# Will this change to a Trainium2 kernel pass its check?

The kernel runs 4 model parts in a row (lintf, samvit, mingru, tinystar) on the 8 cores of one Trainium2 chip. It is written with Tile and Bass and kept as a source tree under src/, which a build step joins into one file. The check builds it, runs it in the instruction-level simulator with the race detector on, and compares the outputs with a reference. The source before the change passes.

## The change

~~~diff
--- a/src/common/arena.py
+++ b/src/common/arena.py
@@ -7,7 +7,7 @@
     "w2": 61440,
     "w3": 11264,
     "w4": 27648,
-    "recv": 17408,
+    "recv": 17664,
     "act": 22528,
 }
 START = {}
--- a/src/common/norm.py
+++ b/src/common/norm.py
@@ -12,8 +12,8 @@
 def centred_halves(p, out, pair, mean, root, shift, mark):
     rows = out.shape[0]
     low = p.dve.after(mark).tensor_scalar(out[:, 0:512], pair[:, 0, :], mean[:rows, 0:1], root[:rows, :], ALU.subtract, ALU.mult)
-    m = p.pool.after(mark).tensor_tensor(shift[:rows, :], mean[:rows, 0:1], root[:rows, :], ALU.mult)
-    m = p.pool.after(m).tensor_scalar(shift[:rows, :], shift[:rows, :], -1.0, None, ALU.mult)
+    m = p.act.after(mark).activation(shift[:rows, :], mean[:rows, 0:1], FN.Identity, scale=root[:rows, :])
+    m = p.act.after(m).activation(shift[:rows, :], shift[:rows, :], FN.Identity, scale=-1.0)
     high = p.act.after(m).activation(out[:, 512:768], pair[:, 1, 0:256], FN.Identity, bias=shift[:rows, :], scale=root[:rows, :])
     return [low, high]
 def mean_square(p, x, junk, total, root, eps, ready):
--- a/src/common/thin.py
+++ b/src/common/thin.py
@@ -1,15 +1,15 @@
-def turned_product(p, bank, w, steps, rows, tiles, ready=None):
+def turned_product(p, bank, w, steps, rows, tiles, ready=None, onto=False):
     for i, (k, x, *marks) in enumerate(steps):
         for j in range(tiles):
             last = i == len(steps) - 1 and j == tiles - 1
-            lane = p.pe.after(ready, marks, bank.free)
+            lane = p.pe.after(ready, marks, None if onto else bank.free)
             m = (lane if last else lane.quiet).matmul(
                 bank.ap[:, j * rows : (j + 1) * rows], w[:, k, j * 128 : j * 128 + 128], x,
-                start=i == 0 and j == 0, stop=last, skip_group_check=True)
+                start=i == 0 and j == 0 and not onto, stop=last, skip_group_check=True)
     return m
-def add_rows(p, outs, src, mark):
+def add_rows(p, outs, src, mark, fresh=()):
     for j, out in enumerate(outs):
         lane = p.pe.after(mark)
-        m = (lane if j == len(outs) - 1 else lane.quiet).matmul(out, src[:, j, :], p.t("ident"), start=False, stop=True, skip_group_check=True)
+        m = (lane if j == len(outs) - 1 else lane.quiet).matmul(out, src[:, j, :], p.t("ident"), start=j in fresh, stop=True, skip_group_check=True)
     return m
 
--- a/src/lintf/attend.py
+++ b/src/lintf/attend.py
@@ -5,12 +5,12 @@
 from src.common.vectors import FOUR, columns
 from src.common.warm import spin
 from src.lintf import config as C
-ALL, ALL_128 = slice(0, 512), slice(0, 128)
+ALL = slice(0, 512)
 def norm(p):
     t, cols = p.t, p.t("l.cols")
     root = statistics(p, t("l.x"), [ALL], t("stat"), t("mean"), t("root")[:, 0:1], C.EPS, p.stream.mark("l.x"))
     xn = centred(p, t("l.xn"), t("l.x"), t("mean"), t("root")[:, 0:1], root)
-    ready = columns(p, cols, [(t("l.wide"), FOUR), (t("l.tall"), [ALL_128])], 7, p.stream.mark("l.vec"), p.act)
+    ready = columns(p, cols[:, 0:8], [(t("l.wide_a"), FOUR)], 7, p.stream.mark("l.wide_a"), p.act)
     low, high = turn(p, t("l.xn"), (0, 1), (FOUR[0:2], FOUR[2:4]), xn)
     marks = []
     for lane, bank, turned, first in ((p.dve, 0, low, 0), (p.act, 1, high, 2)):
@@ -18,18 +18,18 @@
         for n in range(2):
             k = first + n
             m = scaled(p, lane, t("l.hT")[:, k, :], src[:, n * 128 : n * 128 + 128],
-                       C.column(cols, k, C.GAIN_A), C.column(cols, k, C.BIAS_A), [turned, ready])
+                       C.column(cols, C.NORM_A, k, C.GAIN), C.column(cols, C.NORM_A, k, C.BIAS), [turned, ready])
         p.bank[bank].free = m
         marks.append(m)
     return marks
 def keys_values(p, hT):
     t, rows = p.t, p.t("l.rows")
     ones = p.pool.memset(t("l.v")[:, :, 64:65], 1.0)
-    biases = [p.ident_ready, p.stream.mark("l.rows")]
-    spin(p, 6, 3)
+    bias = lambda row: (*bias_row(p, rows, row, ALL, 128), p.stream.mark("l.rows"))
+    spin(p, 6, 2)
     kb, vb = p.bank[2], p.bank[3]
-    k = chain(p, kb.ap, rows_by(t("l.hT"), t("l.wk"), ALL) + [bias_row(p, rows, C.ROW_K, ALL, 128)], [hT, biases, p.stream.mark("l.wk")])
-    v = chain(p, vb.ap, rows_by(t("l.hT"), t("l.wv"), ALL) + [bias_row(p, rows, C.ROW_V, ALL, 128)], [p.stream.mark("l.wv")])
+    k = chain(p, kb.ap, rows_by(t("l.hT"), t("l.wk"), ALL) + [bias(C.ROW_K)], [hT, p.stream.mark("l.wk")])
+    v = chain(p, vb.ap, rows_by(t("l.hT"), t("l.wv"), ALL) + [bias(C.ROW_V)], [p.stream.mark("l.wv")])
     k = elu1(p, t("l.k"), kb, t("l.low"), t("l.exp"), k)
     v = p.act.after(v).copy(t("l.v")[:, :, 0:64], vb.ap.rearrange("p (h f) -> p h f", h=8))
     vb.free = v
--- a/src/lintf/config.py
+++ b/src/lintf/config.py
@@ -1,10 +1,11 @@
 EPS = 1e-5
 FLOOR = 1e-6
-GAIN_A, BIAS_A, GAIN_M, BIAS_M = range(4)
-BIAS_UP = 16
+GAIN, BIAS = range(2)
+NORM_A, NORM_M, BIAS_UP = 0, 8, 16
 ROW_K, ROW_V, ROW_Q, ROW_O, ROW_DOWN = range(5)
-WIDE = ("g_a", "b_a", "g_m", "b_m")
+WIDE_A, WIDE_M = ("g_a", "b_a"), ("g_m", "b_m")
 ROWS = ("b_k", "b_v", "b_q", "b_o", "b_mdown")
-def column(cols, tile, row):
-    return cols[:, 4 * tile + row : 4 * tile + row + 1]
+def column(cols, norm, tile, row):
+    at = norm + 2 * tile + row
+    return cols[:, at : at + 1]
 
--- a/src/lintf/loads.py
+++ b/src/lintf/loads.py
@@ -4,17 +4,20 @@
 def batches(p):
     i, t = (lambda n: p.ins["lintf_" + n]), p.t
     w = lambda name, src: Batch("l." + name, [(t("l." + name), tiled(i(src)))])
+    rows = wide_loads([i(n) for n in C.ROWS], t("l.rows"))
     out = [
         Batch("l.x", [(t("l.x"), i("x"))]),
-        Batch("l.vec", wide_loads([i(n) for n in C.WIDE], t("l.wide")) + tall_loads([i("b_mup")], t("l.tall")), "scalar"),
-        Batch("l.rows", wide_loads([i(n) for n in C.ROWS], t("l.rows")), "scalar"),
+        Batch("l.wide_a", wide_loads([i(n) for n in C.WIDE_A], t("l.wide_a")), "scalar"),
+        Batch("l.rows", rows[:3], "scalar"),
         w("wk", "w_k"),
         w("wv", "w_v"),
         w("wq", "w_q"),
         w("wo", "w_o"),
     ]
     up, down = tiled(i("w_mup")), i("w_mdown").rearrange("(k p) n -> p k n", p=128)
-    out += [Batch(f"l.up{k}", [(t("l.up")[:, k, :], up[:, k, :])]) for k in range(4)]
+    ups = [Batch(f"l.up{k}", [(t("l.up")[:, k, :], up[:, k, :])]) for k in range(4)]
+    vec = wide_loads([i(n) for n in C.WIDE_M], t("l.wide_m")) + tall_loads([i("b_mup")], t("l.tall"))
+    out += [ups[0], Batch("l.vec", vec), Batch("l.rows2", rows[3:]), *ups[1:]]
     out += [Batch(f"l.down{c}", [(t("l.down")[:, 8 * c : 8 * c + 8, :], down[:, 8 * c : 8 * c + 8, :])]) for c in range(2)]
     return out
 
--- a/src/lintf/mix.py
+++ b/src/lintf/mix.py
@@ -2,7 +2,7 @@
 from src.common.isa import ALU
 from src.common.mm import bias_col, bias_row, chain, cols_by, rows_by
 from src.common.turn import bf16, turn
-from src.common.vectors import FOUR
+from src.common.vectors import FOUR, columns
 from src.common.warm import spin
 from src.lintf import config as C
 ALL = slice(0, 512)
@@ -16,7 +16,10 @@
     return elu1(p, t("l.qT").rearrange("p j r -> p (j r)"), bank, t("l.low"), t("l.exp"), m, k)
 def residual(p):
     t = p.t
-    return chain(p, p.bank[RESIDUAL].ap, [(t("ident"), t("l.x")), bias_row(p, t("l.rows"), C.ROW_O, ALL, 128)], p.bank[RESIDUAL].free, part="first")
+    parts = [(t("l.wide_m"), FOUR), (t("l.tall"), [slice(0, 128)])]
+    columns(p, t("l.cols")[:, 8:32], parts, 0, p.stream.mark("l.vec"), p.act)
+    bias = bias_row(p, t("l.rows"), C.ROW_O, ALL, 128)
+    return chain(p, p.bank[RESIDUAL].ap, [(t("ident"), t("l.x")), bias], [p.bank[RESIDUAL].free, p.stream.mark("l.rows2")], part="first")
 def summed(p, states):
     t, bank = p.t, p.bank[6]
     out = bank.ap[:, 0:260]
@@ -43,10 +46,11 @@
     b = p.act.after(high).copy(t("l.mT")[:, 2:4, :], src(3))
     p.bank[2].free, p.bank[3].free = a, b
     return [a, b]
-def stage(p, k, states):
+def stage(p, k, states, idle):
     q = queries(p, k)
     residual(p)
-    spin(p, 4, 7)
+    idle(p)
+    spin(p, 4, 3)
     state = summed(p, states)
     mT = ratio(p, q, state)
     return chain(p, p.bank[RESIDUAL].ap, rows_by(p.t("l.mT"), p.t("l.wo"), ALL), [mT, p.stream.mark("l.wo")], part="next")
--- a/src/lintf/mlp.py
+++ b/src/lintf/mlp.py
@@ -18,7 +18,7 @@
         for n in range(2):
             k = first + n
             m = scaled(p, lane, t("l.h2T")[:, k, :], bf16(p.bank[b])[:, n * 128 : n * 128 + 128],
-                       C.column(cols, k, C.GAIN_M), C.column(cols, k, C.BIAS_M), turned)
+                       C.column(cols, C.NORM_M, k, C.GAIN), C.column(cols, C.NORM_M, k, C.BIAS), turned)
         p.bank[b].free = m
         marks.append(m)
     return marks
--- a/src/lintf/plan.py
+++ b/src/lintf/plan.py
@@ -3,11 +3,12 @@
 A, M = "l_attend", "l_mlp"
 PLAN = [
     *pack("const", 1024, (A, M), [
-        ("l.wide", (4, 512), BF16),
+        ("l.wide_a", (2, 512), BF16),
         ("l.tall", (16, 128), BF16),
         ("l.cols", (128, 32), F32),
         ("l.rows", (5, 512), BF16),
     ]),
+    *pack("recv", 16640, (A, M), [("l.wide_m", (2, 512), BF16)]),
     *pack("w1", 0, (A, M), [
         ("l.wk", (128, 4, 512), BF16),
         ("l.wv", (128, 4, 512), BF16),
--- a/src/mingru/scan.py
+++ b/src/mingru/scan.py
@@ -2,10 +2,9 @@
 from src.common.mm import chain
 from src.common.vectors import columns
 from src.mingru import config as C
-def prepare(p):
+def ahead(p):
     t = p.t
-    p.act.engine.preload_act_table(FN.Silu)
-    m = columns(p, t("m.cols")[:, 0:2], [(t("m.vec"), [slice(0, 128)])], 7, None, p.act)
+    m = columns(p, t("m.cols")[:, 0:2], [(t("m.vec"), [slice(0, 128)])], 2, p.stream.mark("m.vec"), p.act)
     p.pool.after(m).tensor_scalar(t("m.cols")[:, 2:3], t("m.cols")[:, 1:2], C.SHIFT, 0.5, ALU.add, ALU.mult)
 def stage(p, pieces):
     t, cols = p.t, p.t("m.cols")
--- a/src/samvit/attend.py
+++ b/src/samvit/attend.py
@@ -8,11 +8,12 @@
 from src.samvit import config as C
 EVEN, ODD = 5, 6
 Q_BANKS, K_BANKS = (2, 3, 7), (0, 1, 2)
+def ahead(p):
+    parts = [(p.t("s.wide"), JOINED), (p.t("s.wide"), SIX), (p.t("s.tall"), [slice(0, 128)])]
+    columns(p, p.t("s.cols"), parts, 1, p.stream.mark("s.vec"), p.act)
 def prepare(p):
     t = p.t
     p.act.engine.preload_act_table(FN.Exp)
-    parts = [(t("s.wide"), JOINED), (t("s.wide"), SIX), (t("s.tall"), [slice(0, 128)])]
-    p.cols_s = columns(p, t("s.cols"), parts, 7, None, p.act)
     p.dve.tensor_scalar(t("s.half")[:2, :], t("s.rows")[:2, :], 0.5, None, ALU.mult)
     for par, b in enumerate((EVEN, ODD)):
         chain(p, p.bank[b].ap[:, 0:384], [(t("flip"), t("s.hank")[:, par::2, :])], part="first")
@@ -23,13 +24,12 @@
     spin(p, 4, 2, m)
     root = statistics(p, x, C.CHUNKS, t("stat"), t("mean"), t("root")[:, 0:1], C.EPS, m)
     xn = centred(p, t("s.xn")[:, 0:512], x, t("mean"), t("root")[:, 0:1], root)
-    turned = turn(p, t("s.xn")[:, 0:512], (0, 1), (REPEATED[0:3], REPEATED[3:6]), xn)
+    turned = turn(p, t("s.xn")[:, 0:512], (1, 0), (REPEATED[4:6], REPEATED[0:4]), xn)[::-1]
     marks = []
-    for lane, bank in ((p.dve, 0), (p.act, 1)):
-        for n in range(3):
-            i = 3 * bank + n
+    for lane, bank, tiles in ((p.dve, 0, range(0, 4)), (p.act, 1, range(4, 6))):
+        for n, i in enumerate(tiles):
             m = scaled(p, lane, t("s.hT")[:, i, :], bf16(p.bank[bank])[:, n * 128 : n * 128 + 128],
-                       C.column(cols, C.TILES_A, i, C.GAIN_A), C.column(cols, C.TILES_A, i, C.BIAS_A), [turned[bank], p.cols_s])
+                       C.column(cols, C.TILES_A, i, C.GAIN_A), C.column(cols, C.TILES_A, i, C.BIAS_A), turned[bank])
         p.bank[bank].free = m
         marks.append(m)
     return marks
--- a/src/samvit/mlp.py
+++ b/src/samvit/mlp.py
@@ -27,11 +27,10 @@
     row = p.pairs[RESIDUAL][:, :, :].rearrange("p a f -> p (a f)")[:, 0:768]
     root = statistics(p, row, C.COLS, t("stat"), t("mean"), t("root")[:, 0:1], C.EPS, x1)
     xn = centred_halves(p, t("s.xn"), p.pairs[RESIDUAL][:, :, :], t("mean"), t("root")[:, 0:1], t("root")[:, 1:2], root)
-    turned = turn(p, t("s.xn"), (0, 6), (SIX[0:3], SIX[3:6]), xn)
+    turned = turn(p, t("s.xn"), (6, 0), (SIX[4:6], SIX[0:4]), xn)
     marks = []
-    for lane, bank, m0, first in ((p.dve, 0, turned[0], 0), (p.act, 6, turned[1], 3)):
-        for n in range(3):
-            k = first + n
+    for lane, bank, m0, tiles in ((p.dve, 0, turned[1], range(0, 4)), (p.act, 6, turned[0], range(4, 6))):
+        for n, k in enumerate(tiles):
             m = scaled(p, lane, t("s.h2T")[:, k, :], bf16(p.bank[bank])[:, n * 128 : n * 128 + 128],
                        C.column(cols, C.TILES_M, k, C.GAIN_M), C.column(cols, C.TILES_M, k, C.BIAS_M), m0)
         p.bank[bank].free = m
--- a/src/samvit/scores.py
+++ b/src/samvit/scores.py
@@ -41,8 +41,10 @@
     raw = [scores(p, par, qk) for par in range(2)]
     spin(p, 4, 6)
     raised = [softmax(p, par, raw[par]) for par in range(2)]
-    turned = [mixed(p, par, normalise(p, par, raised[par]), v) for par in range(2)]
-    spin(p, 4, 2)
+    turned = [mixed(p, 0, normalise(p, 0, raised[0]), v)]
+    spin(p, 4, 3)
+    turned.append(mixed(p, 1, normalise(p, 1, raised[1]), v))
+    spin(p, 4, 3)
     for par in range(2):
         for j in range(3):
             lane = p.pe.after(turned[par], v, p.bank[MIX].free)
--- a/src/schedule.py
+++ b/src/schedule.py
@@ -1,5 +1,6 @@
 from contextlib import ExitStack
 from src.common import consts, exchange, outputs, slots, warm
+from src.common.isa import ALU, FN
 from src.common.program import Program
 from src.lintf import attend as l_attend
 from src.lintf import loads as l_loads
@@ -31,6 +32,11 @@
     p.stream.add_first(first[:2] + m_own[:1] + [vec])
     for batches in (first[2:], second, m_own[1:], [kn], m_late, t_first, [vn], t_late):
         p.stream.add(batches)
+def ahead(p):
+    s_attend.ahead(p)
+    m_scan.ahead(p)
+    t_query.ahead(p)
+    p.dve.after(p.stream.mark("t.vec")).tensor_scalar(p.t("t.eighth"), p.t("t.rows")[0:2, :], 0.125, None, ALU.mult)
 def run(tc, ins, outs):
     with ExitStack() as stack, tc.manual_schedule():
         p = Program(tc, ins, outs, PLAN, stack)
@@ -48,7 +54,7 @@
             k, mine = l_attend.stage(p)
             states = exchange.gather(p, "states", t("l.states"), t("l.mine").rearrange("p j f -> p (j f)"), mine)
             p.stream.through("l.down1", after=states.here)
-            y = l_mlp.stage(p, l_mix.stage(p, k, states))
+            y = l_mlp.stage(p, l_mix.stage(p, k, states, ahead))
             warm.spin(p, 0, 10)
             rows = exchange.swap(p, "rows", t("l.pair")[:, 0, :], t("l.pair")[:, 1, :], y)
             p.stream.through("s.far", after=rows.here)
@@ -64,12 +70,12 @@
             halves = exchange.scatter(p, "halves", t("s.halves"), t("s.part"), part, "R (m S j) c -> S (R m j) c", m=4, j=4)
             p.stream.through("m.gate", after=halves.here)
         with p.section("mingru"):
-            m_scan.prepare(p)
-            t_keys.turn(p, range(0, 12), (4, 5, 6, 7), t_keys.double(p))
+            p.act.engine.preload_act_table(FN.Silu)
             piece, y1 = m_windows.stage(p, None)
             pieces = exchange.gather(p, "pieces", t("m.pieces"), t("m.piece").rearrange("p k r -> p (k r)"), piece)
             p.stream.through("m.up", after=pieces.here)
-            warm.spin(p, 1, 18)
+            t_keys.turn(p, range(0, 12), (4, 5, 6, 7), t_keys.double(p))
+            warm.spin(p, 1, 7)
             g = m_scan.stage(p, pieces)
             trail = exchange.scatter(p, "trail", t("m.gT"), t("m.g"), g)
             p.stream.through("m.down", after=trail.here)
--- a/src/tinystar/attend.py
+++ b/src/tinystar/attend.py
@@ -53,7 +53,7 @@
         k = (lane if g == 2 else lane.quiet).transpose(dst[:, 128 * g : 128 * g + 128], t("t.mix")[:, g, :], t("ident"))
     by_seq = dst.rearrange("p (b r) -> p b r", r=C.PAD)
     for par in range(2):
-        d = p.dve.after(k).tensor_copy(t("t.mT")[64 * par : 64 * par + 64, :, :].rearrange("p j b -> p b j"), by_seq[:, :, 6 * par : 6 * par + 6])
+        d = p.dve.after(k).tensor_copy(t("t.mT")[64 * par : 64 * par + 64, :, :], by_seq[:, :, 6 * par : 6 * par + 6].rearrange("p b j -> p j b"))
     bank.free = d
     return d
 def stage(p, q, k, v):
@@ -62,14 +62,14 @@
     new = new_values(p, v)
     tops = [highest(p, g, raw[g]) for g in groups]
     marks = [raised(p, g, tops[g]) for g in groups]
-    v = keep_values(p, new)
+    values_ = [keep_values(p, new[0])]
     by_keys = [weights(p, 0, marks[0])]
+    values_.append(keep_values(p, new[1]))
     for g in groups:
         if g < 2:
             by_keys.append(weights(p, g + 1, marks[g + 1]))
-        else:
-            early(p)
-        m = values(p, g, by_keys[g], v)
+        m = values(p, g, by_keys[g], values_)
+    early(p)
     d = p.dve.after(marks[-1]).tensor_reduce(p.t("t.inv"), p.t("t.tot"), X, ALU.add)
     return collected(p, m, p.dve.after(d).reciprocal(p.t("t.inv"), p.t("t.inv")))
 
--- a/src/tinystar/mlp.py
+++ b/src/tinystar/mlp.py
@@ -9,16 +9,15 @@
 from src.tinystar.query import affine, turned
 def project(p, mT):
     t = p.t
-    m = turned_product(p, p.bank[1], t("t.wo"), [(k, t("t.mT")[:, k, :]) for k in range(6)], B, 6, [mT, p.stream.mark("t.wo")])
+    m = turned_product(p, p.bank[1], t("t.wo"), [(k, t("t.mT")[:, k, :]) for k in range(6)], B, 6, [mT, p.stream.mark("t.wo")], onto=True)
     m = p.dve.after(m).tensor_copy(t("t.yT"), p.bank[1].ap[:, 0 : 6 * B].rearrange("p (k r) -> p k r", k=6))
     low, high = banks(p, B)
     outs = [low[:, j * 128 : j * 128 + 128] for j in range(4)] + [high[:, j * 128 : j * 128 + 128] for j in range(2)]
-    x1 = add_rows(p, outs, t("t.yT"), m)
+    x1 = add_rows(p, outs, t("t.yT"), [m, p.bank[4].free, p.bank[5].free], fresh=(0, 4))
     row = p.pairs[PAIR][:B, :, :].rearrange("p a f -> p (a f)")[:, 0:768]
     root = statistics(p, row, C.COLS, t("stat"), t("mean"), t("root")[:, 0:1], C.EPS, x1)
     xn = centred_halves(p, t("t.xn"), p.pairs[PAIR][:B, :, :], t("mean"), t("root")[:, 0:1], t("root")[:, 1:2], root)
     m, src = turned(p, t("t.xn"), SIX, 2, xn)
-    p.dve.tensor_scalar(t("t.eighth"), t("t.rows")[0:2, :], 0.125, None, ALU.mult)
     h2 = affine(p, t("t.h2T"), src, C.TILES_M, C.GAIN_M, C.BIAS_M, m)
     p.act.engine.preload_act_table(FN.Gelu_apprx_tanh)
     p.bank[4].free = p.bank[5].free = p.act.after(xn).copy(t("t.x1"), row)
--- a/src/tinystar/query.py
+++ b/src/tinystar/query.py
@@ -3,16 +3,17 @@
 from src.common.norm import centred, statistics
 from src.common.turn import bf16
 from src.common.vectors import JOINED, REPEATED, SIX, columns
-from src.common.warm import spin
 from src.tinystar import config as C
 B = C.SEQS
-def prepare(p):
+def ahead(p):
     t, pool = p.t, p.pool
     parts = [(t("t.wide"), JOINED), (t("t.wide"), SIX), (t("t.tall"), [slice(0, 128)])]
-    p.cols_t = columns(p, t("t.cols"), parts, 7, None, p.act)
+    columns(p, t("t.cols"), parts, 3, p.stream.mark("t.vec"), p.act)
     pool.tensor_copy(t("t.swap")[:, 0:64], t("ident")[:, 64:128])
     pool.tensor_copy(t("t.swap")[:, 64:128], t("ident")[:, 0:64])
-    pool.tensor_copy(t("t.sel"), t("t.pick"))
+    pool.after(p.stream.mark("t.vec")).tensor_copy(t("t.sel"), t("t.pick"))
+def prepare(p):
+    pool, t = p.pool, p.t
     p.act.engine.preload_act_table(FN.Exp)
     p.zeros = [pool.memset(t("t.qq"), 0.0), pool.memset(t("t.pr")[:, :, 1, 320:384], 0.0)]
 def affine(p, out, src, tiles, gain, bias, mark):
@@ -31,13 +32,11 @@
     x = t("m.y2")[:B, :]
     root = statistics(p, x, C.CHUNKS, t("stat"), t("mean"), t("root")[:, 0:1], C.EPS, None)
     xn = centred(p, t("t.xn")[:, 0:512], x, t("mean"), t("root")[:, 0:1], root)
-    spin(p, 6, 4)
     m, src = turned(p, t("t.xn")[:, 0:512], REPEATED, 0, xn)
-    hT = affine(p, t("t.hT"), src, C.TILES_A, C.GAIN_A, C.BIAS_A, [m, p.cols_t])
+    hT = affine(p, t("t.hT"), src, C.TILES_A, C.GAIN_A, C.BIAS_A, m)
     p.bank[0].free = hT
     p.doubled = p.dve.tensor_copy(t("t.wk")[:, :, 1, :], t("t.wk")[:, :, 0, :])
     p.stream.through("t.down", after=hT)
-    spin(p, 6, 1)
     q, qb = None, p.bank[1]
     for j in range(6):
         q = chain(p, qb.ap[:, j * B : j * B + B], cols_by(t("t.hT"), t("t.wq"), slice(j * 128, j * 128 + 128)), hT)
@@ -75,10 +74,10 @@
             m = (lane if b == seqs[-1] else lane.quiet).matmul(out, t("ident")[:B, b : b + 1], t("t.vnew"), start=True, stop=True)
         marks.append((bank, seqs, m))
     return marks
-def keep_values(p, marks):
-    for bank, seqs, m in marks:
-        src = p.bank[bank].ap[64:65, 0 : 64 * len(seqs)].rearrange("p (b e) -> p b e", e=64)
-        dst = p.t("t.vn")[64:65, seqs[0] : seqs[-1] + 1, 5, :]
-        p.bank[bank].free = p.act.after(m, p.stream.mark("t.vn")).copy(dst, src)
-    return [p.bank[bank].free for bank, _, _ in marks]
+def keep_values(p, part):
+    bank, seqs, m = part
+    src = p.bank[bank].ap[64:65, 0 : 64 * len(seqs)].rearrange("p (b e) -> p b e", e=64)
+    dst = p.t("t.vn")[64:65, seqs[0] : seqs[-1] + 1, 5, :]
+    p.bank[bank].free = p.dve.after(m, p.stream.mark("t.vn")).tensor_copy(dst, src)
+    return p.bank[bank].free
 
--- a/src/tinystar/residual.py
+++ b/src/tinystar/residual.py
@@ -1,12 +1,18 @@
-from src.common.mm import bias_row, chain
+from src.common.mm import bias_col
 from src.tinystar import config as C
 B = C.SEQS
-PAIR = 2
+PAIR, TURNED = 2, 1
+TILES = [slice(j * 128, j * 128 + 128) for j in (0, 1, 2, 3, 0, 1)]
 def banks(p, rows):
     return [p.pairs[PAIR][:rows, 0, :], p.pairs[PAIR][:rows, 1, 0:256]]
 def early(p):
-    t = p.t
-    for c, out in enumerate(banks(p, B)):
-        steps = [(t("ident")[:B, :B], t("m.y2")[:B, C.CHUNKS[c]]), bias_row(p, t("t.rows"), C.ROW_O, C.COLS[c], B)]
-        chain(p, out, steps, [p.bank[4].free, p.bank[5].free], part="first")
+    t, bank = p.t, p.bank[TURNED]
+    for j, cols in enumerate(TILES):
+        out = bank.ap[:, j * B : (j + 1) * B]
+        bias = bias_col(p, t("t.rows"), C.ROW_O, slice(j * 128, j * 128 + 128), B)
+        for a, b in ((t("m.y2")[:B, cols], t("ident")[:B, :B]), bias):
+            lane = p.pe.after(bank.free)
+            start = j == 0 and b is not bias[1]
+            m = (lane if j == 5 and b is bias[1] else lane.quiet).matmul(out, a, b, start=start, stop=True, skip_group_check=True)
+    return m
 
~~~

## Review

The diff adds ahead() to src/schedule.py and hands it to l_mix.stage, so vector columns of later sections are now built during the lintf section. Which batches does the stream carry, in which order, and where do the stream.through points stand relative to the lintf stage?

~~~text
$ cat -n src/schedule.py | sed -n '1,80p'
1	from contextlib import ExitStack
2	from src.common import consts, exchange, outputs, slots, warm
3	from src.common.program import Program
4	from src.lintf import attend as l_attend
5	from src.lintf import loads as l_loads
6	from src.lintf import mix as l_mix
7	from src.lintf import mlp as l_mlp
8	from src.lintf import plan as l_plan
9	from src.mingru import loads as m_loads
10	from src.mingru import mlp as m_mlp
11	from src.mingru import plan as m_plan
12	from src.mingru import scan as m_scan
13	from src.mingru import windows as m_windows
14	from src.samvit import attend as s_attend
15	from src.samvit import loads as s_loads
16	from src.samvit import mlp as s_mlp
17	from src.samvit import plan as s_plan
18	from src.samvit import scores as s_scores
19	from src.tinystar import attend as t_attend
20	from src.tinystar import keys as t_keys
21	from src.tinystar import loads as t_loads
22	from src.tinystar import mlp as t_mlp
23	from src.tinystar import plan as t_plan
24	from src.tinystar import query as t_query
25	from src.tinystar import total as t_total
26	PLAN = [*consts.PLAN, *slots.PLAN, *l_plan.PLAN, *s_plan.PLAN, *m_plan.PLAN, *t_plan.PLAN]
27	def fill(p, core):
28	    first, second = s_loads.batches(p, core)
29	    m_own, m_late = m_loads.batches(p)
30	    vec, kn, vn, t_first, t_late = t_loads.batches(p, core)
31	    p.stream.add_first(first[:2] + m_own[:1] + [vec])
32	    for batches in (first[2:], second, m_own[1:], [kn], m_late, t_first, [vn], t_late):
33	        p.stream.add(batches)
34	def run(tc, ins, outs):
35	    with ExitStack() as stack, tc.manual_schedule():
36	        p = Program(tc, ins, outs, PLAN, stack)
37	        t, nc = p.t, p.nc
38	        p.stream.add(l_loads.batches(p))
39	        side = nc.vector.snap(nc.vector.partition_id() // 4)
40	        p.gathered = slots.gathered(p)
41	        with p.section("lintf"):
42	            p.stream.through("l.up0")
43	            core = nc.sync.partition_id()
44	            fill(p, core)
45	            p.stream.through("t.vec")
46	            consts.make(p)
47	            nc.gpsimd.remote_dma_hostgen_rebase()
48	            k, mine = l_attend.stage(p)
49	            states = exchange.gather(p, "states", t("l.states"), t("l.mine").rearrange("p j f -> p (j f)"), mine)
50	            p.stream.through("l.down1", after=states.here)
51	            y = l_mlp.stage(p, l_mix.stage(p, k, states))
52	            warm.spin(p, 0, 10)
53	            rows = exchange.swap(p, "rows", t("l.pair")[:, 0, :], t("l.pair")[:, 1, :], y)
54	            p.stream.through("s.far", after=rows.here)
55	        with p.section("samvit"):
56	            s_attend.prepare(p)
57	            qk, v = s_attend.stage(p, side)
58	            m_windows.prepare(p)
59	            mT = s_scores.stage(p, qk, v)
60	            heads = exchange.swap(p, "heads", t("s.other"), t("s.mT").rearrange("p j r -> p (j r)"), mT)
61	            p.stream.through("s.down1", after=heads.here)
62	            s_mlp.early(p, mT)
63	            part = s_mlp.stage(p, heads)
64	            halves = exchange.scatter(p, "halves", t("s.halves"), t("s.part"), part, "R (m S j) c -> S (R m j) c", m=4, j=4)
65	            p.stream.through("m.gate", after=halves.here)
66	        with p.section("mingru"):
67	            m_scan.prepare(p)
68	            t_keys.turn(p, range(0, 12), (4, 5, 6, 7), t_keys.double(p))
69	            piece, y1 = m_windows.stage(p, None)
70	            pieces = exchange.gather(p, "pieces", t("m.pieces"), t("m.piece").rearrange("p k r -> p (k r)"), piece)
71	            p.stream.through("m.up", after=pieces.here)
72	            warm.spin(p, 1, 18)
73	            g = m_scan.stage(p, pieces)
74	            trail = exchange.scatter(p, "trail", t("m.gT"), t("m.g"), g)
75	            p.stream.through("m.down", after=trail.here)
76	            m_mlp.early(p)
77	            warm.spin(p, 1, 12)
78	            m_mlp.stage(p, trail)
79	            exchange.to_first(p, "outs", [(p.gathered["y0"], t("l.pair")[:, 1, :]), (p.gathered["y1"], t("m.y1"))], y1)
80	        with p.section("tinystar"):
~~~

src/schedule.py lines 22 to 33 and 38 to 50 show add, add_first, then through t.vec before l_attend.stage and through l.down1 after states.here. The tile-level consequences are not shown there. How does Stream order batches, count their semaphores and build mark, and on which queue does a batch go?

~~~text
$ cat -n src/common/stream.py | sed -n '1,80p'
1	from src.common.lanes import Mark
2	RING = 24
3	class Batch:
4	    def __init__(self, name, loads, queue="sync"):
5	        self.name, self.loads, self.queue = name, loads, queue
6	class Stream:
7	    def __init__(self, program):
8	        self.nc = program.nc
9	        self.ring = [program.tc.alloc_semaphore(f"load{i}") for i in range(RING)]
10	        self.order, self.issued = [], 0
11	        self.begin()
12	    def begin(self):
13	        self.count, self.live, self.done = [0] * RING, {}, []
14	    def add(self, batches):
15	        self.order += batches
16	    def add_first(self, batches):
17	        self.order[:0] = batches
18	    def through(self, name, after=None):
19	        self.hold(after)
20	        while True:
21	            batch = self.order.pop(0)
22	            self.issue(batch)
23	            if batch.name == name:
24	                return
25	    def hold(self, mark):
26	        if mark is not None:
27	            self.nc.sync.wait_ge(mark.sem, mark.count)
28	    def issue(self, batch):
29	        slot = self.issued % RING
30	        self.issued += 1
31	        engine = getattr(self.nc, batch.queue)
32	        if self.count[slot]:
33	            engine.wait_ge(self.ring[slot], self.count[slot])
34	        for dst, src in batch.loads:
35	            engine.dma_start(out=dst, in_=src).then_inc(self.ring[slot], 16)
36	        self.count[slot] += 16 * len(batch.loads)
37	        mark = self.live[batch.name] = Mark(self.ring[slot], self.count[slot])
38	        self.done += [(mark, dst) for dst, _ in batch.loads]
39	        return mark
40	    def mark(self, *names):
41	        return [self.live.get(n) for n in names]
42	    def finish(self, done):
43	        for mark, ap in self.done:
44	            t = ap.tensor
45	            done.setdefault((mark.sem, mark.count), []).append(t[tuple(slice(None) for _ in t.shape)])
~~~

src/common/stream.py line 41 gives None for a name absent from the live table, and lines 29 to 39 put the batches on a 24-slot ring with one summed mark each. Open hazards: t.vec may lack t.rows or t.pick, arena bytes of early columns, l.rows halves, PSUM banks 0 to 3. What does t.vec carry in src/tinystar/loads.py, imported at src/schedule.py line 21?

~~~text
$ cat -n src/tinystar/loads.py | sed -n '1,50p'
1	import numpy as np
2	from concourse import bass
3	from src.common.stream import Batch
4	from src.common.vectors import tall_loads, tiled, wide_loads
5	from src.tinystar import config as C
6	def cache(p, core, name, tile):
7	    src = p.ins[f"tinystar_{name}_past"].rearrange("(m s j) o n e -> m s j (o n) e", m=3, s=8)
8	    loads = []
9	    for m in range(3):
10	        mine = src[m, bass.ds(core, 1), :, :, :].rearrange("s j n e -> (s j) n e")
11	        rows = slice(4 * m, 4 * m + 4)
12	        for part, first, deep in ((tile[0:64, rows, :, :], 0, 6), (tile[64:128, rows, 0:5, :], 384, 5)):
13	            keys = mine[:, first : first + 64 * deep, :].rearrange("j (p t) e -> p j t e", t=deep)
14	            loads.append((part, keys))
15	    return loads
16	def selection():
17	    out = np.zeros((8, 12, 96), np.float32)
18	    for r in range(8):
19	        for i in range(12):
20	            out[r, i, 32 * (i // 4) + 4 * r + i % 4] = 1
21	    return out
22	def batches(p, core):
23	    i, t = (lambda n: p.ins["tinystar_" + n]), p.t
24	    split = lambda tile, src: list(zip((tile[:, 0:4], tile[:, 4:6]), tiled(i(src), joined=True)))
25	    plain = lambda name, src: Batch("t." + name, [(t("t." + name), i(src).rearrange("(k p) n -> p k n", p=128))])
26	    row = lambda n: i(n).rearrange("(a n) -> a n", a=1)
27	    table = p.nc.inline_tensor(selection(), name="row_selection")
28	    own = [
29	        Batch("t.vec", wide_loads([i(n) for n in C.WIDE], t("t.wide")) + tall_loads([i(n) for n in C.TALL], t("t.tall")) + [
30	            (t("t.rows")[0:1, :], row("b_o")),
31	            (t("t.rows")[1:2, :], row("b_down")),
32	            (t("t.rows")[2:3, 0:64], row("b_k")),
33	            (t("t.rows")[2:3, 64:128], row("b_k")),
34	            (t("t.rows")[3:4, 0:64], row("b_v")),
35	            (t("t.pick"), table[bass.ds(core, 1), :, :].rearrange("a i n -> (a i) n")),
36	        ]),
37	        Batch("t.kn", cache(p, core, "k", t("t.kn"))),
38	        Batch("t.vn", cache(p, core, "v", t("t.vn"))),
39	    ]
40	    first = [Batch("t.wq", split(t("t.wq"), "w_q")), Batch("t.wk", split(t("t.wk")[:, :, 0, :], "w_k")), Batch("t.wv", split(t("t.wv"), "w_v"))]
41	    return *own, first, [plain("wo", "w_o"), Batch("t.up", [(t("t.up"), tiled(i("w_up")))]), plain("down", "w_down")]
~~~

src/common/stream.py line 41 makes a mark depend on an exact batch name, and the diff places l.wide_m at recv 16640 while early columns write s.cols, m.cols, t.cols, t.swap, t.sel and t.eighth. At which arena offset and for which sections does the plan place the t tiles among these?

~~~text
$ grep -rnE 'pack\(|"(const|recv)"|"[smt]\.(cols|swap|sel|eighth|wide|tall|vec|rows|pick|half)"' src
src/tinystar/query.py:11:    parts = [(t("t.wide"), JOINED), (t("t.wide"), SIX), (t("t.tall"), [slice(0, 128)])]
src/tinystar/query.py:12:    p.cols_t = columns(p, t("t.cols"), parts, 7, None, p.act)
src/tinystar/query.py:13:    pool.tensor_copy(t("t.swap")[:, 0:64], t("ident")[:, 64:128])
src/tinystar/query.py:14:    pool.tensor_copy(t("t.swap")[:, 64:128], t("ident")[:, 0:64])
src/tinystar/query.py:15:    pool.tensor_copy(t("t.sel"), t("t.pick"))
src/tinystar/query.py:19:    four = p.t("t.cols")[:, tiles : tiles + 24].rearrange("p (k v) -> p k v", v=4)
src/tinystar/query.py:30:    t, cols = p.t, p.t("t.cols")
src/tinystar/query.py:48:    s = chain(p, p.bank[0].ap[:, 0 : 6 * B], [(t("t.swap"), t("t.qT").rearrange("p k r -> p (k r)"))], [q, p.bank[0].free])
src/tinystar/query.py:60:    k = chain(p, kb.ap[:, 0:B], cols_by(t("t.hT"), wk, slice(0, 128)) + [bias_col(p, t("t.rows"), C.ROW_K, slice(0, 128), B)], [hT, p.doubled])
src/tinystar/query.py:65:    steps = rows_by(t("t.hT"), t("t.wv"), slice(0, 64)) + [bias_row(p, t("t.rows"), C.ROW_V, slice(0, 64), B)]
src/tinystar/mlp.py:21:    p.dve.tensor_scalar(t("t.eighth"), t("t.rows")[0:2, :], 0.125, None, ALU.mult)
src/tinystar/mlp.py:29:    hid = up_gelu(p, t("t.hid"), x, t("t.up"), t("t.cols"), C.BIAS_UP, (0, 1, 2), h2s.there, [p.stream.mark("t.up")] * 3, per_bank=1)
src/tinystar/mlp.py:32:        steps = [(t("t.sel"), t("t.x1")[:, C.COLS[c]]), bias_row(p, t("t.eighth"), C.ROW_DOWN, C.COLS[c], C.TOTAL)] + [(t("t.hid")[:, j, :], t("t.down")[:, j, C.COLS[c]], hid[j], p.stream.mark("t.down")) for j in range(3)]
src/tinystar/plan.py:5:    *pack("const", 12192, (FIRST, S), [
src/tinystar/plan.py:6:        ("t.wide", (4, 768), BF16),
src/tinystar/plan.py:7:        ("t.tall", (9, 128), BF16),
src/tinystar/plan.py:8:        ("t.cols", (128, 58), F32),
src/tinystar/plan.py:9:        ("t.rows", (4, 768), BF16),
src/tinystar/plan.py:10:        ("t.eighth", (2, 768), BF16),
src/tinystar/plan.py:11:        ("t.pick", (12, 96), F32),
src/tinystar/plan.py:12:        ("t.sel", (12, 96), BF16),
src/tinystar/plan.py:13:        ("t.swap", (128, 128), BF16),
src/tinystar/plan.py:15:    *pack("w4", 0, (FIRST, A), [
src/tinystar/plan.py:20:    *pack("w1", 36864, ("s_attend", A), [
src/tinystar/plan.py:25:    *pack("w2", 20480, ("m_scan", S), [
src/tinystar/plan.py:30:    *pack("act", 2048, (A, S), [
src/tinystar/plan.py:47:    *pack("w2", 0, (A, S), [
src/tinystar/plan.py:51:    *pack("w2", 9216, (M, S), [
src/tinystar/loads.py:29:        Batch("t.vec", wide_loads([i(n) for n in C.WIDE], t("t.wide")) + tall_loads([i(n) for n in C.TALL], t("t.tall")) + [
src/tinystar/loads.py:30:            (t("t.rows")[0:1, :], row("b_o")),
src/tinystar/loads.py:31:            (t("t.rows")[1:2, :], row("b_down")),
src/tinystar/loads.py:32:            (t("t.rows")[2:3, 0:64], row("b_k")),
src/tinystar/loads.py:33:            (t("t.rows")[2:3, 64:128], row("b_k")),
src/tinystar/loads.py:34:            (t("t.rows")[3:4, 0:64], row("b_v")),
src/tinystar/loads.py:35:            (t("t.pick"), table[bass.ds(core, 1), :, :].rearrange("a i n -> (a i) n")),
src/tinystar/residual.py:10:        steps = [(t("ident")[:B, :B], t("m.y2")[:B, C.CHUNKS[c]]), bias_row(p, t("t.rows"), C.ROW_O, C.COLS[c], B)]
src/samvit/mlp.py:16:        steps = [(t("ident"), x[:, C.CHUNKS[c]]), bias_row(p, t("s.rows"), C.ROW_O, cols, 128)]
src/samvit/mlp.py:26:    t, cols = p.t, p.t("s.cols")
src/samvit/mlp.py:48:    hid = up_gelu(p, t("s.hid"), t("s.h2T"), t("s.up"), t("s.cols"), C.BIAS_UP, (0, 1, 6, 7), h2, [p.stream.mark("s.up0", "s.up1", "s.up2")] * 3)
src/samvit/mlp.py:50:        steps = [bias_row(p, t("s.half"), C.ROW_DOWN, C.COLS[c], 128)]
(83 lines in all)
~~~

src/tinystar/loads.py lines 29 to 36 put t.rows rows 0 and 1 whole and t.pick in t.vec, which closes the inputs of t.eighth and t.sel; src/tinystar/plan.py lines 5 to 13 open at FIRST. Which offsets and first stages hold recv, const, s.cols and m.cols, and do s.vec and m.vec exist as batches?

~~~text
$ grep -rnE 'pack\(.*\[|"(s|m)\.(cols|wide|tall|vec|rows|half)", \(|"recv"|^[A-Z]+(, [A-Z]+)* = "|Batch\("[sm]\.vec|FIRST =|first = \[' src
src/tinystar/plan.py:3:FIRST, A, M, S = "l_attend", "t_attend", "t_mlp", "t_sum"
src/tinystar/plan.py:5:    *pack("const", 12192, (FIRST, S), [
src/tinystar/plan.py:15:    *pack("w4", 0, (FIRST, A), [
src/tinystar/plan.py:20:    *pack("w1", 36864, ("s_attend", A), [
src/tinystar/plan.py:25:    *pack("w2", 20480, ("m_scan", S), [
src/tinystar/plan.py:30:    *pack("act", 2048, (A, S), [
src/tinystar/plan.py:47:    *pack("w2", 0, (A, S), [
src/tinystar/plan.py:51:    *pack("w2", 9216, (M, S), [
src/tinystar/loads.py:40:    first = [Batch("t.wq", split(t("t.wq"), "w_q")), Batch("t.wk", split(t("t.wk")[:, :, 0, :], "w_k")), Batch("t.wv", split(t("t.wv"), "w_v"))]
src/samvit/plan.py:3:FIRST, A, M = "l_attend", "s_attend", "s_mlp"
src/samvit/plan.py:5:    *pack("const", 3456, (FIRST, M), [
src/samvit/plan.py:6:        ("s.wide", (4, 768), BF16),
src/samvit/plan.py:7:        ("s.tall", (18, 128), BF16),
src/samvit/plan.py:8:        ("s.cols", (128, 66), F32),
src/samvit/plan.py:9:        ("s.rows", (3, 768), BF16),
src/samvit/plan.py:10:        ("s.half", (3, 768), BF16),
src/samvit/plan.py:12:    *pack("w2", 0, (FIRST, M), [
src/samvit/plan.py:22:    *pack("act", 0, (A, M), [
src/samvit/plan.py:27:    *pack("act", 4096, (A, M), [
src/samvit/plan.py:37:    *pack("act", 11392, (A, M), [
src/samvit/loads.py:12:    first = [
src/samvit/loads.py:13:        Batch("s.vec", wide_loads([i(n) for n in C.WIDE], t("s.wide")) + tall_loads([i(n) for n in C.TALL], t("s.tall"))),
src/common/slots.py:3:PLAN = pack("recv", 0, ("l_attend", "t_sum"), [
src/common/arena.py:10:    "recv": 17408,
src/common/consts.py:3:FIRST, LAST = "l_attend", "t_sum"
src/common/consts.py:4:PLAN = pack("const", 0, (FIRST, LAST), [
src/common/exchange.py:6:TO_FIRST = 4 * 16 + 4 * 8
src/mingru/plan.py:3:FIRST, A, G, M, T = "l_attend", "m_scan", "m_gates", "m_mlp", "t_attend"
src/mingru/plan.py:5:    *pack("const", 8608, (FIRST, M), [
src/mingru/plan.py:6:        ("m.vec", (2, 128), BF16),
src/mingru/plan.py:7:        ("m.cols", (128, 3), F32),
src/mingru/plan.py:8:        ("m.rows", (1, 512), BF16),
src/mingru/plan.py:14:    *pack("w3", 0, (FIRST, M), [
src/mingru/plan.py:20:    *pack("w1", 0, ("s_attend", M), [
src/mingru/plan.py:25:    *pack("act", 0, (A, T), [("m.y1", (64, 768), BF16)]),
src/mingru/plan.py:26:    *pack("act", 2048, (A, M), [
src/mingru/plan.py:32:    *pack("act", 5120, (A, M), [
src/mingru/plan.py:40:    *pack("act", 12288, (A, T), [
src/mingru/loads.py:9:    small = Batch("m.vec", tall_loads([i("b_u"), i("b_f")], t("m.vec")) + [
src/lintf/plan.py:3:A, M = "l_attend", "l_mlp"
(43 lines in all)
~~~

The diff loads l.rows in two batches and runs columns on banks 0 to 3, and src/common/stream.py line 41 gives the marks. How is columns defined, that is, does it touch rows or banks beyond those just loaded or free?

~~~text
$ grep -rnE . src/common/vectors.py
1:from src.common.isa import BF16
2:def every(step, k, start=0):
3:    return slice(start + k, start + 128 * step, step)
4:FOUR = [every(4, k) for k in range(4)]
5:SIX = [every(6, k) for k in range(6)]
6:JOINED = FOUR + [every(2, k, 512) for k in range(2)]
7:REPEATED = FOUR + [every(2, k) for k in range(2)]
8:def tiled(src, joined=False):
9:    if joined:
10:        return [src[0:512, :].rearrange("(p k) n -> p k n", k=4), src[512:768, :].rearrange("(p k) n -> p k n", k=2)]
11:    return src.rearrange("(p k) n -> p k n", p=128)
12:def wide_loads(vectors, stack):
13:    return [(stack[i : i + 1, : v.shape[0]], v.rearrange("(a n) -> a n", a=1)) for i, v in enumerate(vectors)]
14:def tall_loads(vectors, stack):
15:    loads, at = [], 0
16:    for v in vectors:
17:        n = v.shape[0] // 128
18:        loads.append((stack[at : at + n, :], v.rearrange("(a n) -> a n", n=128)))
19:        at += n
20:    assert at == stack.shape[0]
21:    return loads
22:def columns(p, cols, parts, bank, ready, lane):
23:    dst = p.bank[bank].ap.bitcast(BF16)
24:    at, todo = 0, [(stack, s) for stack, slices in parts for s in slices]
25:    for i, (stack, s) in enumerate(todo):
26:        rows = stack.shape[0]
27:        step = rows + rows % 2
28:        lane_ = p.pe.after(ready, p.ident_ready, p.bank[bank].free)
29:        m = (lane_ if i == len(todo) - 1 else lane_.quiet).transpose(dst[:, at : at + rows], stack[:, s], p.t("ident")[:rows, :rows])
30:        at += step
31:    src = dst[:, 0:at]
32:    out = lane.after(m).copy(cols[:, 0:at], src) if lane is p.act else lane.after(m).tensor_copy(cols[:, 0:at], src)
33:    p.bank[bank].free = out
34:    return out
~~~

The diff starts the K and V bias rows after a load of rows 0 to 2 of l.rows, and the new src/tinystar/residual.py calls bias_col with widths of 128. What do bias_row, bias_col and chain read in src/common/mm.py, the module that src/lintf/mix.py imports in the diff?

~~~text
$ cat -n src/common/mm.py | sed -n '1,60p'
1	def chain(p, out, steps, ready=None, part=None):
2	    for i, (a, b, *marks) in enumerate(steps):
3	        last = i == len(steps) - 1
4	        lane = p.pe.after(ready, marks)
5	        m = (lane if last else lane.quiet).matmul(out, a, b, start=part != "next" and i == 0, stop=last, skip_group_check=part is not None)
6	    return m
7	def rows_by(xT, w, cols):
8	    return [(xT[:, k, :], w[:, k, cols]) for k in range(xT.shape[1])]
9	def cols_by(xT, w, cols):
10	    return [(w[:, k, cols], xT[:, k, :]) for k in range(xT.shape[1])]
11	def bias_row(p, stack, i, cols, rows):
12	    n = i + 1
13	    return (p.t("ident")[:n, i : i + 1].to_broadcast([n, rows]), stack[:n, cols])
14	def bias_col(p, stack, i, cols, rows):
15	    n = i + 1
16	    return (stack[:n, cols], p.t("ident")[:n, i : i + 1].to_broadcast([n, rows]))
~~~

src/common/mm.py lines 13 and 16 read only rows below i+1, closing the l.rows split; plans open s, m and t const at l_attend; columns waits ident_ready and bank.free. Left open: recv 16640, banks in lintf, scores, and tinystar. Which banks do weights, values and collected write around early and keep_values?

~~~text
$ cat -n src/tinystar/attend.py | sed -n '1,80p'
1	from src.common.isa import ALU, FN, X, XY
2	from src.common.turn import bf16
3	from src.tinystar import config as C
4	from src.tinystar.query import keep_values, new_values
5	from src.tinystar.residual import early
6	SIZES = (384, 321)
7	MIX = 3
8	def scores(p, g, q, k):
9	    t, pair = p.t, p.pairs[1 + g]
10	    for s in range(C.PER_GROUP):
11	        b, out = C.PER_GROUP * g + s, slice(C.PAD * s, C.PAD * s + C.PAD)
12	        for half in range(2):
13	            lo = 64 * half
14	            lane = p.pe.after(q, k, p.bank[2 + 2 * g].free, p.bank[3 + 2 * g].free)
15	            last = s == 3 and half == 1
16	            m = (lane if last else lane.quiet).matmul(pair[out, half, 0:384], t("t.qq")[lo : lo + 64, b, :], t("t.kT")[lo : lo + 64, b, :, :].rearrange("p i n -> p (i n)"), start=True, stop=True)
17	    return m
18	def highest(p, g, m):
19	    return p.dve.after(m).tensor_reduce(p.t("t.top")[:, g : g + 1], p.pairs[1 + g][:, :, 0:384], XY, ALU.max, negate=True)
20	def raised(p, g, top):
21	    t, pair = p.t, p.pairs[1 + g]
22	    for half, n in enumerate(SIZES):
23	        m = p.act.after(top, p.zeros).activation(t("t.pr")[:, g, half, 0:n], pair[:, half, 0:n], FN.Exp, bias=t("t.top")[:, g : g + 1], accum_out=t("t.tot")[:, g, half : half + 1])
24	    p.bank[2 + 2 * g].free = p.bank[3 + 2 * g].free = m
25	    return m
26	def weights(p, g, m):
27	    t, bank = p.t, p.bank[2 + 2 * g]
28	    dst = bf16(bank)[:, 0:768].rearrange("p (j r) -> p j r", j=6)
29	    for j in range(6):
30	        lane = p.pe.after(m, bank.free)
31	        a = (j // 2) * 128
32	        k = (lane if j == 5 else lane.quiet).transpose(dst[:, j, :], t("t.pr")[:, g, j % 2, a : a + 128], t("ident"))
33	    bank.free = p.dve.after(k).tensor_copy(t("t.prT")[:, g, :, :], dst)
34	    return bank.free
35	def values(p, g, m, v):
36	    t, out = p.t, p.bank[MIX].ap[:, 64 * g : 64 * g + 64]
37	    for j in range(6):
38	        n = 128 if j < 5 else 65
39	        for s in range(C.PER_GROUP):
40	            b, rows = C.PER_GROUP * g + s, slice(C.PAD * s, C.PAD * s + C.PAD)
41	            lane = p.pe.after(m, p.stream.mark("t.vn"), v if j == 5 else None, p.bank[MIX].free)
42	            last = j == 5 and s == 3
43	            r = (lane if last else lane.quiet).matmul(out[rows, :], t("t.prT")[:n, g, j, rows], t("t.vn")[:n, b, j, :], start=j == 0, stop=j == 5)
44	    return r
45	def collected(p, m, inv):
46	    t, bank = p.t, p.bank[0]
47	    src = p.bank[MIX].ap[:, 0:192].rearrange("p (g e) -> p g e", g=3)
48	    d = p.dve.after(m, inv).tensor_tensor(t("t.mix"), src, t("t.inv").rearrange("p (g a) -> p g a", a=1).to_broadcast([128, 3, 64]), ALU.mult)
49	    p.bank[MIX].free = d
50	    dst = bf16(bank)[0:64, 0:384]
51	    for g in range(C.GROUPS):
52	        lane = p.pe.after(d, bank.free)
53	        k = (lane if g == 2 else lane.quiet).transpose(dst[:, 128 * g : 128 * g + 128], t("t.mix")[:, g, :], t("ident"))
54	    by_seq = dst.rearrange("p (b r) -> p b r", r=C.PAD)
55	    for par in range(2):
56	        d = p.dve.after(k).tensor_copy(t("t.mT")[64 * par : 64 * par + 64, :, :].rearrange("p j b -> p b j"), by_seq[:, :, 6 * par : 6 * par + 6])
57	    bank.free = d
58	    return d
59	def stage(p, q, k, v):
60	    groups = range(C.GROUPS)
61	    raw = [scores(p, g, q, k) for g in groups]
62	    new = new_values(p, v)
63	    tops = [highest(p, g, raw[g]) for g in groups]
64	    marks = [raised(p, g, tops[g]) for g in groups]
65	    v = keep_values(p, new)
66	    by_keys = [weights(p, 0, marks[0])]
67	    for g in groups:
68	        if g < 2:
69	            by_keys.append(weights(p, g + 1, marks[g + 1]))
70	        else:
71	            early(p)
72	        m = values(p, g, by_keys[g], v)
73	    d = p.dve.after(marks[-1]).tensor_reduce(p.t("t.inv"), p.t("t.tot"), X, ALU.add)
74	    return collected(p, m, p.dve.after(d).reciprocal(p.t("t.inv"), p.t("t.inv")))
~~~

The diff drops waits on cols_t and splits keep_values per bank in src/tinystar/query.py, whose line 48 already showed bank 0 in use. In which banks do new_values and the q, k, v products land, and where is bank 1 marked free before early writes it?

~~~text
$ cat -n src/tinystar/query.py | sed -n '19,84p'
19	    four = p.t("t.cols")[:, tiles : tiles + 24].rearrange("p (k v) -> p k v", v=4)
20	    column = lambda v: four[:, :, v : v + 1].to_broadcast([128, 6, B])
21	    m = p.dve.after(mark).tensor_tensor(p.t("t.hf"), src, column(gain), ALU.mult)
22	    return p.dve.after(m).tensor_tensor(out, p.t("t.hf"), column(bias), ALU.add)
23	def turned(p, xn, tiles, bank, mark):
24	    dst = bf16(p.bank[bank])[:, 0 : 6 * B]
25	    for n, s in enumerate(tiles):
26	        lane = p.pe.after(mark, p.bank[bank].free)
27	        m = (lane if n == 5 else lane.quiet).transpose(dst[:, n * B : n * B + B], xn[:, s], p.t("ident")[:B, :B])
28	    return m, dst.rearrange("p (k r) -> p k r", k=6)
29	def stage(p):
30	    t, cols = p.t, p.t("t.cols")
31	    x = t("m.y2")[:B, :]
32	    root = statistics(p, x, C.CHUNKS, t("stat"), t("mean"), t("root")[:, 0:1], C.EPS, None)
33	    xn = centred(p, t("t.xn")[:, 0:512], x, t("mean"), t("root")[:, 0:1], root)
34	    spin(p, 6, 4)
35	    m, src = turned(p, t("t.xn")[:, 0:512], REPEATED, 0, xn)
36	    hT = affine(p, t("t.hT"), src, C.TILES_A, C.GAIN_A, C.BIAS_A, [m, p.cols_t])
37	    p.bank[0].free = hT
38	    p.doubled = p.dve.tensor_copy(t("t.wk")[:, :, 1, :], t("t.wk")[:, :, 0, :])
39	    p.stream.through("t.down", after=hT)
40	    spin(p, 6, 1)
41	    q, qb = None, p.bank[1]
42	    for j in range(6):
43	        q = chain(p, qb.ap[:, j * B : j * B + B], cols_by(t("t.hT"), t("t.wq"), slice(j * 128, j * 128 + 128)), hT)
44	    out = qb.ap[:, 0 : 6 * B].rearrange("p (k r) -> p k r", k=6)
45	    bias = cols[:, C.BIAS_Q : C.BIAS_Q + 6].rearrange("p (k a) -> p k a", a=1).to_broadcast([128, 6, B])
46	    q = p.dve.after(q).tensor_tensor(t("t.hf"), out, bias, ALU.add)
47	    q = p.dve.after(q).tensor_scalar(t("t.qT"), t("t.hf"), C.SCALE, None, ALU.mult)
48	    s = chain(p, p.bank[0].ap[:, 0 : 6 * B], [(t("t.swap"), t("t.qT").rearrange("p k r -> p (k r)"))], [q, p.bank[0].free])
49	    swapped = p.bank[0].ap[:, 0 : 6 * B].rearrange("p (k r) -> p k r", k=6)
50	    marks = []
51	    for lo, even, odd in ((0, t("t.qT"), swapped), (64, swapped, t("t.qT"))):
52	        for first, src in ((0, even), (6, odd)):
53	            dst, part = t("t.qq")[lo : lo + 64, :, first : first + 6], src[lo : lo + 64, :, :].rearrange("p k r -> p r k")
54	            marks.append(p.act.after(s, p.zeros).copy(dst, part) if src is swapped else p.dve.after(s, p.zeros).tensor_copy(dst, part))
55	    p.bank[0].free = marks
56	    return marks, new_key(p, hT), new_rows(p, hT)
57	def new_key(p, hT):
58	    t, kb = p.t, p.bank[2]
59	    wk = t("t.wk").rearrange("p k a e -> p k (a e)")
60	    k = chain(p, kb.ap[:, 0:B], cols_by(t("t.hT"), wk, slice(0, 128)) + [bias_col(p, t("t.rows"), C.ROW_K, slice(0, 128), B)], [hT, p.doubled])
61	    kb.free = p.act.after(k).copy(t("t.kT")[64:128, :, 2, 64], kb.ap[64:128, 0:B])
62	    return kb.free
63	def new_rows(p, hT):
64	    t, vb = p.t, p.bank[3]
65	    steps = rows_by(t("t.hT"), t("t.wv"), slice(0, 64)) + [bias_row(p, t("t.rows"), C.ROW_V, slice(0, 64), B)]
66	    v = chain(p, vb.ap[:B, 0:64], steps, [hT, vb.free])
67	    vb.free = p.act.after(v).copy(t("t.vnew"), vb.ap[:B, 0:64])
68	    return vb.free
69	def new_values(p, v):
70	    t, marks = p.t, []
71	    for bank, seqs in ((0, range(0, 8)), (1, range(8, B))):
72	        for b in seqs:
73	            lane = p.pe.after(v, p.bank[bank].free)
74	            out = p.bank[bank].ap[64:65, (b % 8) * 64 : (b % 8) * 64 + 64]
75	            m = (lane if b == seqs[-1] else lane.quiet).matmul(out, t("ident")[:B, b : b + 1], t("t.vnew"), start=True, stop=True)
76	        marks.append((bank, seqs, m))
77	    return marks
78	def keep_values(p, marks):
79	    for bank, seqs, m in marks:
80	        src = p.bank[bank].ap[64:65, 0 : 64 * len(seqs)].rearrange("p (b e) -> p b e", e=64)
81	        dst = p.t("t.vn")[64:65, seqs[0] : seqs[-1] + 1, 5, :]
82	        p.bank[bank].free = p.act.after(m, p.stream.mark("t.vn")).copy(dst, src)
83	    return [p.bank[bank].free for bank, _, _ in marks]
~~~

src/tinystar/attend.py lines 7, 27, 46 and src/tinystar/query.py line 71 use banks 3, 2/4/6, 0 and 0/1, so within the stage of src/tinystar/attend.py early shares bank 1 with new_values, whose free mark keep_values sets; the q product used bank 1 before that (query.py lines 41 to 46). In lintf, which banks are written and freed before columns takes banks 0 to 3?

~~~text
$ grep -rnE 'bank\[|free|RESIDUAL =|bank =|def |spin\(' src/lintf
src/lintf/mix.py:9:RESIDUAL = 7
src/lintf/mix.py:10:def queries(p, k):
src/lintf/mix.py:11:    t, bank = p.t, p.bank[5]
src/lintf/mix.py:17:def residual(p):
src/lintf/mix.py:19:    return chain(p, p.bank[RESIDUAL].ap, [(t("ident"), t("l.x")), bias_row(p, t("l.rows"), C.ROW_O, ALL, 128)], p.bank[RESIDUAL].free, part="first")
src/lintf/mix.py:20:def summed(p, states):
src/lintf/mix.py:21:    t, bank = p.t, p.bank[6]
src/lintf/mix.py:23:    m = chain(p, out, [(t("ident"), t("l.states")[:, s, :]) for s in range(8)], [states.there, bank.free])
src/lintf/mix.py:25:def ratio(p, q, state):
src/lintf/mix.py:30:            lane = p.pe.after(q, state, p.bank[par].free)
src/lintf/mix.py:32:    spin(p, 4, 3)
src/lintf/mix.py:39:    p.bank[0].free = p.bank[1].free = d
src/lintf/mix.py:41:    src = lambda b: bf16(p.bank[b])[:, 0:256].rearrange("p (k r) -> p k r", k=2)
src/lintf/mix.py:44:    p.bank[2].free, p.bank[3].free = a, b
src/lintf/mix.py:46:def stage(p, k, states):
src/lintf/mix.py:49:    spin(p, 4, 7)
src/lintf/mix.py:52:    return chain(p, p.bank[RESIDUAL].ap, rows_by(p.t("l.mT"), p.t("l.wo"), ALL), [mT, p.stream.mark("l.wo")], part="next")
src/lintf/config.py:8:def column(cols, tile, row):
src/lintf/mlp.py:10:def norm(p, x1):
src/lintf/mlp.py:11:    t, cols, bank = p.t, p.t("l.cols"), p.bank[RESIDUAL]
src/lintf/mlp.py:14:    bank.free = xn
src/lintf/mlp.py:20:            m = scaled(p, lane, t("l.h2T")[:, k, :], bf16(p.bank[b])[:, n * 128 : n * 128 + 128],
src/lintf/mlp.py:22:        p.bank[b].free = m
src/lintf/mlp.py:25:def stage(p, x1):
src/lintf/mlp.py:26:    t, bank = p.t, p.bank[RESIDUAL]
src/lintf/mlp.py:28:    spin(p, 4, 6)
src/lintf/mlp.py:33:    m = chain(p, bank.ap, [bias_row(p, t("l.rows"), C.ROW_DOWN, ALL, 128)] + steps, bank.free, part="next")
src/lintf/loads.py:4:def batches(p):
src/lintf/attend.py:9:def norm(p):
src/lintf/attend.py:17:        src = bf16(p.bank[bank])
src/lintf/attend.py:22:        p.bank[bank].free = m
src/lintf/attend.py:25:def keys_values(p, hT):
src/lintf/attend.py:29:    spin(p, 6, 3)
src/lintf/attend.py:30:    kb, vb = p.bank[2], p.bank[3]
src/lintf/attend.py:35:    vb.free = v
src/lintf/attend.py:37:def share(p, kv):
src/lintf/attend.py:38:    t, bank = p.t, p.bank[4]
src/lintf/attend.py:44:    bank.free = p.dve.after(m).tensor_copy(t("l.mine"), out)
src/lintf/attend.py:45:    return bank.free
src/lintf/attend.py:46:def stage(p):
(41 lines in all)
~~~

src/common/slots.py line 3 starts a pack at recv 0 living from l_attend to t_sum, and the diff puts l.wide_m at recv 16640 with recv grown to 17664. Do the slot tiles end by 16640, and how do spin and turn guard banks?

~~~text
$ grep -rnE '^ +\("|^ +"w|"recv"|"act"|"const"|assert|LIMIT|def (spin|turn|section|pack)|barrier|begin\(|finish\(|\.free|START\[|bank\[|yield' src/common
src/common/slots.py:3:PLAN = pack("recv", 0, ("l_attend", "t_sum"), [
src/common/slots.py:4:    ("l.states", (128, 8, 260), BF16),
src/common/slots.py:5:    ("l.pair", (128, 2, 512), BF16),
src/common/slots.py:6:    ("s.other", (128, 384), BF16),
src/common/slots.py:7:    ("s.halves", (128, 768), BF16),
src/common/slots.py:8:    ("m.pieces", (128, 8, 192), BF16),
src/common/slots.py:9:    ("m.gT", (128, 8, 40), BF16),
src/common/slots.py:10:    ("t.h2s", (128, 8, 72), BF16),
src/common/slots.py:11:    ("t.shares", (96, 8, 96), BF16),
src/common/slots.py:12:    ("t.all", (96, 8, 96), BF16),
src/common/turn.py:4:def turn(p, src, banks, tiles, ready):
src/common/turn.py:8:        dst = bf16(p.bank[b])
src/common/turn.py:11:            lane = p.pe.after(ready, p.bank[b].free)
src/common/warm.py:1:def spin(p, bank, count, after=None):
src/common/warm.py:4:    out = p.bank[bank].ap.rearrange("p (a n) -> p a n", a=4)
src/common/warm.py:6:        lane = p.pe.after(after, p.bank[bank].free)
src/common/arena.py:5:    "const": 18176,
src/common/arena.py:6:    "w1": 49152,
src/common/arena.py:7:    "w2": 61440,
src/common/arena.py:8:    "w3": 11264,
src/common/arena.py:9:    "w4": 27648,
src/common/arena.py:10:    "recv": 17408,
src/common/arena.py:11:    "act": 22528,
src/common/arena.py:15:    START[_name] = sum(SIZES[k] for k in START)
src/common/arena.py:18:def pack(region, start, span, items):
src/common/arena.py:24:        out.append((name, START[region] + at, free, shape, dtype, (STAGES.index(span[0]), STAGES.index(span[1]))))
src/common/arena.py:26:    assert at <= SIZES[region], f"{region}: {at} bytes packed, {SIZES[region]} in the region"
src/common/arena.py:29:    assert len({p[0] for p in plan}) == len(plan), "two tensors of one name"
src/common/stream.py:11:        self.begin()
src/common/stream.py:12:    def begin(self):
src/common/stream.py:42:    def finish(self, done):
src/common/lanes.py:14:        self.begin()
src/common/lanes.py:15:    def begin(self):
src/common/consts.py:4:PLAN = pack("const", 0, (FIRST, LAST), [
src/common/consts.py:5:    ("ident", (128, 128), BF16),
src/common/consts.py:6:    ("flip", (128, 128), BF16),
src/common/consts.py:7:    ("half", (128, 1), F32),
src/common/consts.py:8:    ("stat", (128, 2, 6), F32),
src/common/consts.py:9:    ("mean", (128, 2), F32),
src/common/consts.py:10:    ("root", (128, 4), F32),
(60 lines in all)
~~~

The diff splits the list of mixed products in src/samvit/scores.py with spins on bank 4 between and after them. Does bank 4 hold scores, transposed weights or a mixed output that is still to be read when the new spins write it?

~~~text
$ cat -n src/samvit/scores.py | sed -n '1,62p'
1	from src.common.isa import ALU, FN, X
2	from src.common.turn import bf16
3	from src.common.warm import spin
4	from src.samvit.attend import EVEN, ODD
5	MIX = 7
6	def scores(p, par, qk):
7	    t, lo, bank = p.t, par * 64, p.bank[(EVEN, ODD)[par]]
8	    for j in range(3):
9	        lane = p.pe.after(qk)
10	        m = (lane if j == 2 else lane.quiet).matmul(bank.ap[:, j * 128 : j * 128 + 128], t("s.qT")[lo : lo + 64, j, :], t("s.kT")[lo : lo + 64, j, :], start=False, stop=True, skip_group_check=True)
11	    return m
12	def softmax(p, par, m):
13	    t, bank = p.t, p.bank[(EVEN, ODD)[par]]
14	    s = bank.ap[:, 0:384].rearrange("p (j r) -> p j r", j=3)
15	    top, total, pr = t("s.top")[:, par, :], t("s.sum")[:, par, :], t("s.pr")[:, par, :, :]
16	    m = p.dve.after(m).tensor_reduce(top, s, X, ALU.max, negate=True)
17	    for j in range(3):
18	        m = p.act.after(m).activation(pr[:, j, :], s[:, j, :], FN.Exp, bias=top[:, j : j + 1], accum_out=total[:, j : j + 1])
19	    bank.free = m
20	    return m
21	def normalise(p, par, m):
22	    t = p.t
23	    total, pr = t("s.sum")[:, par, :], t("s.pr")[:, par, :, :]
24	    m = p.dve.after(m).reciprocal(total, total)
25	    marks = [p.dve.after(m).tensor_scalar(pr[:, j, :], pr[:, j, :], total[:, j : j + 1], None, ALU.mult) for j in range(3)]
26	    return marks
27	def mixed(p, par, marks, v):
28	    t, lo, bank = p.t, par * 64, p.bank[par]
29	    dst = bf16(bank)[:, 0:384].rearrange("p (j r) -> p j r", j=3)
30	    for j in range(3):
31	        lane = p.pe.after(marks[j], bank.free)
32	        m = (lane if j == 2 else lane.quiet).transpose(dst[:, j, :], t("s.pr")[:, par, j, :], t("ident"))
33	    if par == 0:
34	        m = p.dve.after(m).tensor_copy(t("s.prT")[:, par, :, :], dst)
35	    else:
36	        m = p.act.after(m).copy(t("s.prT")[:, par, :, :], dst)
37	    bank.free = m
38	    return m
39	def stage(p, qk, v):
40	    t, out = p.t, p.bank[MIX].ap[:, 0:384].rearrange("p (j r) -> p j r", j=3)
41	    raw = [scores(p, par, qk) for par in range(2)]
42	    spin(p, 4, 6)
43	    raised = [softmax(p, par, raw[par]) for par in range(2)]
44	    turned = [mixed(p, par, normalise(p, par, raised[par]), v) for par in range(2)]
45	    spin(p, 4, 2)
46	    for par in range(2):
47	        for j in range(3):
48	            lane = p.pe.after(turned[par], v, p.bank[MIX].free)
49	            last = par == 1 and j == 2
50	            m = (lane if last else lane.quiet).matmul(out[par * 64 : par * 64 + 64, j, :], t("s.v")[:, 2 * j + par, :], t("s.prT")[:, par, j, :], start=True, stop=True)
51	    return p.dve.after(m).tensor_copy(t("s.mT"), out)
~~~

The lines show slots of 4160+2048+768+1536+3072+640+1152+1536+1536 = 16448 bytes, below 16640; mixed on banks 0 and 1, not 4; lintf banks 0 and 1 freed in norm. The section border, elu1, the key turn's bank marks and SBUF's limit were not shown and stay open, though likely harmless. Does the changed kernel pass the check?

## Verdict

1. The change builds the s, m and t columns, t.sel, t.swap and t.eighth inside lintf, splits the lintf vectors and l.rows, and turns the tinystar residual into bank 1.
2. Inputs: t.vec is issued before l_attend.stage (schedule.py 45) and carries t.rows and t.pick (tinystar/loads.py 29-36). The early consumers of loaded inputs now wait on stream marks. The t, s and m const packs open at l_attend.
3. t.swap reads ident without its own mark, but m_scan.ahead first makes Pool wait for a copy behind ident_ready (vectors.py 28-32).
4. l.rows: bias_row and bias_col read rows below i+1 (mm.py 12-16), so K, V and Q need the three rows loaded first; O waits for l.rows2.
5. l.vec now follows states.here, but the states send precedes l_mix.stage, so no cycle appears.
6. l.wide_m starts at 16640; the slots sum to 16448. The SBUF limit was not read; 256 bytes more likely fit.
7. Greatest risk: bank 1 from early to project. new_values uses it, keep_values frees it and early waits; weights use 2, 4 and 6, values 3, collected 0. One start per bank serves the accumulation; fresh=(0, 4) starts banks 4 and 5.
8. Open: the section border, although query.py 32 already reads m.y2 with no mark; elu1's bank mark; key-turn banks. All are likely sound.

Forecast: passes.

## The check

~~~text
tile_stack_lintf_samvit_mingru_tinystar.py: 46 modules, 1558 lines
Relative error of output 0 in the simulator: 2.730e-03
Relative error of output 1 in the simulator: 4.127e-03
Relative error of output 2 in the simulator: 5.179e-03
Relative error of output 3 in the simulator: 6.184e-03
1 passed
~~~

## What the pass rests on

The changed kernel passed with relative errors from 2.730e-03 to 6.184e-03. The l.rows split leaves rows 3 and 4 to a load issued after states.here. Which waits stand on the PE lane between that load and the bias row in residual in src/lintf/mix.py?

~~~text
$ cat -n src/lintf/mix.py | sed -n '8,58p'
8	ALL = slice(0, 512)
9	RESIDUAL = 7
10	def queries(p, k):
11	    t, bank = p.t, p.bank[5]
12	    for j in range(4):
13	        s = slice(j * 128, j * 128 + 128)
14	        steps = cols_by(t("l.hT"), t("l.wq"), s) + [bias_col(p, t("l.rows"), C.ROW_Q, s, 128)]
15	        m = chain(p, bank.ap[:, s], steps, p.stream.mark("l.wq"))
16	    return elu1(p, t("l.qT").rearrange("p j r -> p (j r)"), bank, t("l.low"), t("l.exp"), m, k)
17	def residual(p):
18	    t = p.t
19	    parts = [(t("l.wide_m"), FOUR), (t("l.tall"), [slice(0, 128)])]
20	    columns(p, t("l.cols")[:, 8:32], parts, 0, p.stream.mark("l.vec"), p.act)
21	    bias = bias_row(p, t("l.rows"), C.ROW_O, ALL, 128)
22	    return chain(p, p.bank[RESIDUAL].ap, [(t("ident"), t("l.x")), bias], [p.bank[RESIDUAL].free, p.stream.mark("l.rows2")], part="first")
23	def summed(p, states):
24	    t, bank = p.t, p.bank[6]
25	    out = bank.ap[:, 0:260]
26	    m = chain(p, out, [(t("ident"), t("l.states")[:, s, :]) for s in range(8)], [states.there, bank.free])
27	    return p.act.after(m).copy(t("l.state").rearrange("p j f -> p (j f)"), out)
28	def ratio(p, q, state):
29	    t, pair = p.t, p.pairs[0]
30	    for par in range(2):
31	        lo, out = par * 64, pair[:, par, 0:260].rearrange("p (j f) -> p j f", j=4)
32	        for j in range(4):
33	            lane = p.pe.after(q, state, p.bank[par].free)
34	            m = (lane if j == 3 else lane.quiet).matmul(out[:, j, :], t("l.qT")[lo : lo + 64, j, :], t("l.state")[lo : lo + 64, j, :], start=True, stop=True)
35	    spin(p, 4, 3)
36	    both = pair[:, :, 0:260].rearrange("p a (j f) -> p a j f", j=4)
37	    den = t("l.den")
38	    d = p.dve.after(m).tensor_scalar(den, both[:, :, :, 64:65], C.FLOOR, None, ALU.add)
39	    d = p.dve.after(d).reciprocal(den, den)
40	    mixed = t("l.mix").rearrange("p (j a) f -> p a j f", a=2)
41	    d = p.dve.after(d).tensor_tensor(mixed, both[:, :, :, 0:64], den.to_broadcast([128, 2, 4, 64]), ALU.mult)
42	    p.bank[0].free = p.bank[1].free = d
43	    low, high = turn(p, t("l.mix").rearrange("p h f -> p (h f)"), (2, 3), (FOUR[0:2], FOUR[2:4]), d)
44	    src = lambda b: bf16(p.bank[b])[:, 0:256].rearrange("p (k r) -> p k r", k=2)
45	    a = p.dve.after(low).tensor_copy(t("l.mT")[:, 0:2, :], src(2))
46	    b = p.act.after(high).copy(t("l.mT")[:, 2:4, :], src(3))
47	    p.bank[2].free, p.bank[3].free = a, b
48	    return [a, b]
49	def stage(p, k, states, idle):
50	    q = queries(p, k)
51	    residual(p)
52	    idle(p)
53	    spin(p, 4, 3)
54	    state = summed(p, states)
55	    mT = ratio(p, q, state)
56	    return chain(p, p.bank[RESIDUAL].ap, rows_by(p.t("l.mT"), p.t("l.wo"), ALL), [mT, p.stream.mark("l.wo")], part="next")
~~~

In src/lintf/attend.py line 44 the tile l.mine is written before the states gather. How does after in src/common/lanes.py collect marks, and does it drop waits or add any that the caller did not name?

~~~text
$ cat -n src/common/lanes.py | sed -n '1,80p'
1	EPOCH = [0]
2	class Mark:
3	    def __init__(self, sem, count):
4	        self.sem, self.count, self.epoch = sem, count, EPOCH[0]
5	class Quiet:
6	    def __init__(self, lane):
7	        self.lane = lane
8	    def __getattr__(self, op):
9	        return lambda *args, **how: self.lane.issue(op, False, args, how)
10	class Lane:
11	    def __init__(self, name, engine, sem):
12	        self.name, self.engine, self.sem = name, engine, sem
13	        self.quiet = Quiet(self)
14	        self.begin()
15	    def begin(self):
16	        self.count, self.covered, self.seen, self.touched = 0, True, {}, {}
17	    def after(self, *marks):
18	        for m in marks:
19	            if isinstance(m, (list, tuple)):
20	                self.after(*m)
21	            elif m is not None and m.epoch == EPOCH[0] and self.seen.get(id(m.sem), 0) < m.count:
22	                self.engine.wait_ge(m.sem, m.count)
23	                self.seen[id(m.sem)] = m.count
24	        return self
25	    def issue(self, op, marked, args, how):
26	        for a in (*args, *how.values()):
27	            tensor = getattr(a, "tensor", None)
28	            if tensor is not None and tensor.name not in self.touched:
29	                self.touched[tensor.name] = a
30	        inst = getattr(self.engine, op)(*args, **how)
31	        self.covered = marked
32	        if not marked:
33	            return None
34	        inst.then_inc(self.sem, 1)
35	        self.count += 1
36	        return Mark(self.sem, self.count)
37	    def __getattr__(self, op):
38	        return lambda *args, **how: self.issue(op, True, args, how)
~~~

src/common/lanes.py lines 17 to 24 emit just the named waits, dropping None marks, other epochs and counts already met; src/lintf/mix.py line 22 names l.rows2 for the bias row, and columns on line 20 is handed l.vec as its one load mark, beside ident_ready and the bank's free mark. Without the l.rows2 mark, is the read of row 3 still ordered after its load?

The split of l.rows leaves rows 3 and 4 to the batch l.rows2, issued on the sync queue after states.here and behind l.vec. ROW_O is 3, so the bias row in residual reads rows 0 to 3, and the l.rows2 mark in src/lintf/mix.py line 22 guards that read. The earlier waits on l.rows cover rows 0 to 2, and l.vec is another batch with its own semaphore. With the mark gone, PE can read row 3 while its load is in flight: a data race, or an uninitialized read if PE arrives first.

~~~diff
--- a/src/lintf/mix.py
+++ b/src/lintf/mix.py
@@ -19,7 +19,7 @@
     parts = [(t("l.wide_m"), FOUR), (t("l.tall"), [slice(0, 128)])]
     columns(p, t("l.cols")[:, 8:32], parts, 0, p.stream.mark("l.vec"), p.act)
     bias = bias_row(p, t("l.rows"), C.ROW_O, ALL, 128)
-    return chain(p, p.bank[RESIDUAL].ap, [(t("ident"), t("l.x")), bias], [p.bank[RESIDUAL].free, p.stream.mark("l.rows2")], part="first")
+    return chain(p, p.bank[RESIDUAL].ap, [(t("ident"), t("l.x")), bias], [p.bank[RESIDUAL].free], part="first")
 def summed(p, states):
     t, bank = p.t, p.bank[6]
     out = bank.ap[:, 0:260]
~~~

The build should succeed and the run should fail at the bias-row matmul of residual: likely a RaceCondition on l.rows between the l.rows2 load and PE, or an uninitialized read of l.rows if the load has not landed.

~~~text
tile_stack_lintf_samvit_mingru_tinystar.py: 46 modules, 1558 lines
E   concourse.bass_interp.WorkerRaceCondition: Worker process crashed during simulation: 1 (exit code 1), 2 (exit code 1), 3 (exit code 1), 4 (exit code 1), 5 (exit code 1), 6 (exit code 1), 7 (exit code 1), 8 (exit code 1)
E   Worker 1 raised bass_rust.RaceCondition: Single-core race (core 0)
E   READ(timed_kernel/l.rows_96) without proper synchronization with prior op WRITE(timed_kernel/l.rows_96) that updates load13 to 16, but this READ only waited on load13 >= 0. The prior op is SDMA packets on HWDGE queue of SP (qSPDynamicHW) engines 0 (#36 on engine 0).
E   Prior Instruction I-300 :  SP DMACopy out=[dt.bfloat16@timed_kernel/l.rows_96_set+1536:[[512, 1], [1, 512]]] in=[dt.bfloat16@lintf_b_o_set:[[512, 1], [1, 512]]] queue=qSPDynamicHW mode=Copy oob_is_err=True cce_op=AluOpType.bypass single_packet=False ant_dge_precooked=True  update:S[load13]+=16 layer=timed_kernel
E   Current Instruction I-348 :  PE Matmult out=[dt.float32@pair3_set+512:[[1024, 128], [1, 512]]] in=[dt.bfloat16@timed_kernel/l.rows_96_set:[[512, 4], [1, 512]], dt.bfloat16@timed_kernel/ident_185_set+3:[[128, 4], [0, 128]]] start_tensor_calc=False stop_tensor_calc=True tile_size=(32, 128) tile_position=(0, 0)  update:S[lane_pe]++1 layer=timed_kernel
E   Prior WRITE AP: PhysicalAccessPattern(ap=[[512, 1], [1, 512]], offset=1536, dtype=dt.bfloat16, dynamic_ap_info=None, memref='timed_kernel/l.rows_96', memsetref='timed_kernel/l.rows_96_set', shape_register=None, bass_ap=None)
E   Current READ AP: PhysicalAccessPattern(ap=[[512, 4], [1, 512]], offset=0, dtype=dt.bfloat16, dynamic_ap_info=None, memref='timed_kernel/l.rows_96', memsetref='timed_kernel/l.rows_96_set', shape_register=None, bass_ap=None)
E   Shadow view of prior WRITE:171
E   Shadow view of current READ:187
E   Prior Instruction Traceback:
E     File "test_sim_stack_lintf_samvit_mingru_tinystar.py", line 1161, in test_tile_stack_lintf_samvit_mingru_tinystar
E       _rtest()
E     File "test_sim_stack_lintf_samvit_mingru_tinystar.py", line 867, in test_tile_stack_lintf_samvit_mingru_tinystar
E       _ret = tile_stack_lintf_samvit_mingru_tinystar_kernel(tc, ins, outs)
E     File "src/main.py:16, in tile_stack_lintf_samvit_mingru_tinystar_kernel
E       schedule__run(tc, ins, outs)
E     File "src/schedule.py:56, in schedule__run
E       p.stream.through("l.down1", after=states.here)
E     File "src/common/stream.py:22, in through
E       self.issue(batch)
E     File "src/common/stream.py:35, in issue
E       engine.dma_start(out=dst, in_=src).then_inc(self.ring[slot], 16)
E   Current Instruction Traceback:
E     File "test_sim_stack_lintf_samvit_mingru_tinystar.py", line 1161, in test_tile_stack_lintf_samvit_mingru_tinystar
E       _rtest()
E     File "test_sim_stack_lintf_samvit_mingru_tinystar.py", line 867, in test_tile_stack_lintf_samvit_mingru_tinystar
E       _ret = tile_stack_lintf_samvit_mingru_tinystar_kernel(tc, ins, outs)
E     File "src/main.py:16, in tile_stack_lintf_samvit_mingru_tinystar_kernel
E       schedule__run(tc, ins, outs)
E     File "src/schedule.py:57, in schedule__run
E       y = lintf_mlp__stage(p, lintf_mix__stage(p, k, states, schedule__ahead))
E     File "src/lintf/mix.py:51, in lintf_mix__stage
E       lintf_mix__residual(p)
E     File "src/lintf/mix.py:22, in lintf_mix__residual
E       return common_mm__chain(p, p.bank[lintf_mix__RESIDUAL].ap, [(t("ident"), t("l.x")), bias], [p.bank[lintf_mix__RESIDUAL].free], part="first")
E     File "src/common/mm.py:5, in common_mm__chain
E       m = (lane if last else lane.quiet).matmul(out, a, b, start=part != "next" and i == 0, stop=last, skip_group_check=part is not None)
E     File "src/common/lanes.py:38, in <lambda>
E       return lambda *args, **how: self.issue(op, True, args, how)
E     File "src/common/lanes.py:30, in issue
E       inst = getattr(self.engine, op)(*args, **how)
E   caused by RuntimeError: in instruction I-348: OpDebugInfo(OpDebugInfoData { op_name: None, tensorizer_id: None, filename: Some("tile_stack_lintf_samvit_mingru_tinystar.py"), lineno: Some(94), bass_funcname: Some("common_lanes__Lane.issue"), kernel_name: Some("test_tile_stack_lintf_samvit_mingru_tinystar:timed_kernel"), 
E   (The other workers' errors are in this exception's `raised`, and on stderr.)
1 failed
~~~

## Why

The split of l.rows in src/lintf/loads.py moves rows 3 and 4 into batch l.rows2. In src/lintf/mix.py the bias row of residual reads rows 0 to 3, and line 22 makes PE wait for the l.rows2 mark. With that mark removed, the run failed with RaceCondition: the PE matmul read l.rows having waited on load13 >= 0 alone, while the load of lintf_b_o into row 3, on queue qSPDynamicHW, raises load13 to 16. With the mark, the changed kernel passed. The runs isolate this wait; no other part of the change was broken separately.

In these runs the kernel held where PE had waited, at the matmul or earlier, for the batches loading the l.rows rows it read, and failed where the read of row 3 lacked that wait.

Read before the verdict: src/schedule.py:1-80, src/common/stream.py:1-80, src/tinystar/loads.py:1-50, src/common/mm.py:1-60, src/tinystar/attend.py:1-80, src/tinystar/query.py:19-84, src/samvit/scores.py:1-62.
